# Will this change to a Trainium2 kernel pass its check?

The kernel runs 3 model parts in a row (amd135, samvit, qwen05) on the 8 cores of one Trainium2 chip. It is written with Tile and Bass and kept as a source tree under src/, which a build step joins into one file. The check builds it, runs it in the instruction-level simulator with the race detector on, and compares the outputs with a reference. The source before the change passes.

## The change

~~~diff
--- a/src/samvit/ffn.py
+++ b/src/samvit/ffn.py
@@ -1,10 +1,11 @@
-from src.common import ffn, norm
+from src.common import ffn, handover, norm
 from src.common.env import ACT, ALU, BF16, F32, P
 from src.common.ffn import OTHER, OWN
 from src.common.matmul import HALF, accumulate, column_groups
 from src.samvit.config import D, EPS, GROUPS
 ORDER = ((OWN, 0), (OWN, 1), (OTHER, 0), (OTHER, 1), (OTHER, 2), (OWN, 2))
 BLOCKS = HALF // P
+BANKS = (6, 7, 7, 0)
 class Ffn:
     def __init__(self, env, talk):
         self.env, self.talk, a = env, talk, env.arena
@@ -43,7 +44,7 @@
     def D(self, i):
         env, who = self.env, (OTHER, OWN)[i // 2]
         lo, hi = column_groups(D)[i % 2]
-        ps, hidT = env.arena.banks("s.ps_down", 7 - i // 2, [P, hi - lo], F32), self.hidT[who]
+        ps, hidT = env.arena.banks("s.ps_down", BANKS[i], [P, hi - lo], F32), self.hidT[who]
         w = [env.stream.get(f"s.w_down{g}") for g in range(GROUPS)]
         accumulate(env, ps[:], [(hidT[:, c, :], w[c // BLOCKS][:, c % BLOCKS, lo:hi]) for c in range(hidT.shape[1])])
         self.sums[i] = ps
@@ -58,7 +59,9 @@
             self.env.residual.add(self.sums[i][:], cols)
         if i < 2 and self.out == 2:
             ffn.share(self.talk, "y", self.there[:], self.back[:])
-    def end(self, y, cols):
-        env = self.env
-        env.dve.tensor_tensor(out=y[:, cols], in0=self.back[:, cols], in1=env.arena["x"][:, cols], op=ALU.add)
+    def E(self, i):
+        a, cols = self.env.arena, slice(*column_groups(D)[i])
+        y = a["s.y"][:, cols]
+        self.env.pool.tensor_tensor(out=y, in0=self.back[:, cols], in1=a["x"][:, cols], op=ALU.add)
+        handover.rows_to_root(self.talk, f"y1.{i}", y, a[f"s.yall{i}"])
 
--- a/src/samvit/plan.py
+++ b/src/samvit/plan.py
@@ -19,7 +19,7 @@
         b("table", (32, HEADS, 480), BF16, "setup", "a0.qkv"),
         b("flips", (32, 4, 32), BF16, "a0.qkv"),
         b("bias", (P, HEADS, 2, P), BF16, "a0.qkv", attn),
-        b("y", (P, D), BF16, DOWN, "q.out"),
+        b("y", (P, D), BF16, HIDDEN, "q.out"),
         *(b(f"yall{i}", (P, CORES - 1, hi - lo), BF16, qkv, "q.out") for i, (lo, hi) in enumerate(column_groups(D))),
         b("mixed", (P, D), BF16, attn, merge),
         b("mixT", (P, CHUNKS, P), BF16, merge),
--- a/src/schedule.py
+++ b/src/schedule.py
@@ -32,8 +32,7 @@
 from src.samvit.ffn import Ffn
 STAGES = ["setup", *amd_plan.STAGES, *sam_plan.STAGES, *qwen_plan.STAGES]
 LIMIT = 206 * 1024
-FILL = dict(norm="A4 P5", products="A5 F3", turn="F4", turned="F5", scores="D1", part1="C1", part3="D0", mix="C0")
-FILL |= dict(gather="D2 D3 C2 C3")
+FILL = dict(norm="A4 P5", products="A5 F3", turn="F4 F5 D1 D0", turned="C1 C0", scores="D2", part1="D3 C2", part3="C3 E0 E1")
 BY_HAND = {ENG.PE, ENG.Activation, ENG.DVE, ENG.SP, ENG.Pool}
 def prepare(env, sbuf, psum):
     bufs = [Buf("x", (P, D), F32, "setup", "q.merge"), *consts.buffers(STAGES[-1]), *root.buffers("setup", STAGES[-1])]
@@ -125,9 +124,6 @@
         qwen_merge.run(env, talk, fill)
         env.stream.hold(a["q.all"][:, 0, :].bitcast(BF16))
         handover.store(env, a["a.y"][:], a["a.yall"], env.outs[0])
-        for i, (lo, hi) in enumerate(column_groups(SAM_D)):
-            ffn.end(a["s.y"], slice(lo, hi))
-            handover.rows_to_root(talk, f"y1.{i}", a["s.y"][:, lo:hi], a[f"s.yall{i}"])
         qwen_ffn.run(env)
         qwen_output.send(env, talk)
         qwen_output.run(env, talk)
~~~

## Review

The change moves the last SAM feed-forward step into fill slots, alters PSUM bank numbers and lengthens the life of s.y. What does src/samvit/ffn.py hold before the change?

~~~text
$ cat -n src/samvit/ffn.py | sed -n '1,70p'
1	from src.common import ffn, norm
2	from src.common.env import ACT, ALU, BF16, F32, P
3	from src.common.ffn import OTHER, OWN
4	from src.common.matmul import HALF, accumulate, column_groups
5	from src.samvit.config import D, EPS, GROUPS
6	ORDER = ((OWN, 0), (OWN, 1), (OTHER, 0), (OTHER, 1), (OTHER, 2), (OWN, 2))
7	BLOCKS = HALF // P
8	class Ffn:
9	    def __init__(self, env, talk):
10	        self.env, self.talk, a = env, talk, env.arena
11	        self.hT, self.hidT = [a["s.n2.hT"], a["s.other.hT"]], [a[f"s.hid{i}T"] for i in range(2)]
12	        self.pre, self.hid = ([a[f"s.{n}{i}"] for i in range(count)] for n, count in (("pre", 2), ("hid", 3)))
13	        self.there, self.back = a["s.there"], a["s.back"]
14	        self.ps, self.sums, self.out = {}, {}, 0
15	    def do(self, pieces):
16	        for p in pieces.split():
17	            getattr(self, p[0])(int(p[1:]))
18	    def norm(self):
19	        env, col = self.env, lambda n: lambda c: self.env.columns["s"].col(n, c)
20	        norm.ln_features(env, "s.n2", env.arena["x"], col("g_m"), col("b_m"), EPS, (4, 5))
21	    def share(self):
22	        env, x = self.env, self.env.arena["x"]
23	        ffn.share(self.talk, "hT", self.hT[OWN][:], self.hT[OTHER][:])
24	        env.pool.tensor_tensor(out=x[:], in0=x[:], in1=env.arena["s.b_down"][:], op=ALU.add)
25	    def P(self, k):
26	        who, g = ORDER[k]
27	        w, ps = self.env.stream.get(f"s.w_up{g}"), self.env.arena.banks("s.psU", 6 + k % 2, [P, HALF], F32)
28	        accumulate(self.env, ps[:], [(self.hT[who][:, c, :], w[:, c, :]) for c in range(w.shape[1])])
29	        self.ps[k] = ps
30	        if k == len(ORDER) - 1:
31	            self.env.stream.free(*(f"s.w_up{i}" for i in range(GROUPS)))
32	    def A(self, k):
33	        g, pre = ORDER[k][1], self.pre[k % 2]
34	        bias = self.env.arena["s.b_up"][:, g * HALF : (g + 1) * HALF]
35	        self.env.dve.tensor_tensor(out=pre[:], in0=self.ps[k][:], in1=bias, op=ALU.add)
36	        self.env.act.activation(self.hid[k % 3][:], pre[:], ACT.Gelu_apprx_tanh)
37	    def F(self, k):
38	        who, g = ORDER[k]
39	        ps = self.env.arena.banks("s.psH", 5, [P, BLOCKS, P], BF16)
40	        for b in range(BLOCKS):
41	            self.env.pe.transpose(ps[:, b, :], self.hid[k % 3][:, b * P : (b + 1) * P], self.env.consts.ident[:])
42	        self.env.act.copy(self.hidT[who][:, g * BLOCKS : (g + 1) * BLOCKS, :], ps[:])
43	    def D(self, i):
44	        env, who = self.env, (OTHER, OWN)[i // 2]
45	        lo, hi = column_groups(D)[i % 2]
46	        ps, hidT = env.arena.banks("s.ps_down", 7 - i // 2, [P, hi - lo], F32), self.hidT[who]
47	        w = [env.stream.get(f"s.w_down{g}") for g in range(GROUPS)]
48	        accumulate(env, ps[:], [(hidT[:, c, :], w[c // BLOCKS][:, c % BLOCKS, lo:hi]) for c in range(hidT.shape[1])])
49	        self.sums[i] = ps
50	        if len(self.sums) == 4:
51	            env.stream.free(*(f"s.w_down{g}" for g in range(GROUPS)))
52	    def C(self, i):
53	        cols = slice(*column_groups(D)[i % 2])
54	        if i < 2:
55	            self.env.dve.tensor_copy(out=self.there[:, cols], in_=self.sums[i][:])
56	            self.out += 1
57	        else:
58	            self.env.residual.add(self.sums[i][:], cols)
59	        if i < 2 and self.out == 2:
60	            ffn.share(self.talk, "y", self.there[:], self.back[:])
61	    def end(self, y, cols):
62	        env = self.env
63	        env.dve.tensor_tensor(out=y[:, cols], in0=self.back[:, cols], in1=env.arena["x"][:, cols], op=ALU.add)
~~~

The file shows D placing s.ps_down in bank 7 or 6, and end adding s.back and x into y on DVE; the caller of end was not shown there. What order of pieces, fill slots and calls does src/schedule.py hold?

~~~text
$ cat -n src/schedule.py | sed -n '1,80p'
1	from src import windows
2	from src.amd135 import attention as amd_attention
3	from src.amd135 import ffn as amd_ffn
4	from src.amd135 import merge as amd_merge
5	from src.amd135 import plan as amd_plan
6	from src.amd135 import qkv as amd_qkv
7	from src.amd135 import setup as amd_setup
8	from src.amd135.config import D, LAYERS
9	from src.common import consts, handover, root
10	from src.common.arena import Arena, Buf
11	from src.common.env import BF16, ENG, F32, P
12	from src.common.exchange import Exchange
13	from src.common.flow import Flow
14	from src.common.matmul import column_groups
15	from src.common.residual import Residual
16	from src.common.stream import Stream
17	from src.qwen05 import attention as qwen_attention
18	from src.qwen05 import ffn as qwen_ffn
19	from src.qwen05 import inputs as qwen_inputs
20	from src.qwen05 import merge as qwen_merge
21	from src.qwen05 import output as qwen_output
22	from src.qwen05 import plan as qwen_plan
23	from src.qwen05 import qkv as qwen_qkv
24	from src.qwen05 import setup as qwen_setup
25	from src.samvit import attention as sam_attention
26	from src.samvit import merge as sam_merge
27	from src.samvit import plan as sam_plan
28	from src.samvit import qkv as sam_qkv
29	from src.samvit import setup as sam_setup
30	from src.samvit.config import D as SAM_D
31	from src.samvit.early import Early
32	from src.samvit.ffn import Ffn
33	STAGES = ["setup", *amd_plan.STAGES, *sam_plan.STAGES, *qwen_plan.STAGES]
34	LIMIT = 206 * 1024
35	FILL = dict(norm="A4 P5", products="A5 F3", turn="F4", turned="F5", scores="D1", part1="C1", part3="D0", mix="C0")
36	FILL |= dict(gather="D2 D3 C2 C3")
37	BY_HAND = {ENG.PE, ENG.Activation, ENG.DVE, ENG.SP, ENG.Pool}
38	def prepare(env, sbuf, psum):
39	    bufs = [Buf("x", (P, D), F32, "setup", "q.merge"), *consts.buffers(STAGES[-1]), *root.buffers("setup", STAGES[-1])]
40	    bufs += [*amd_plan.buffers(), *sam_plan.buffers(), *qwen_plan.buffers()]
41	    env.arena = a = Arena(sbuf, psum, bufs, STAGES, LIMIT)
42	    env.stream = Stream(env, a.top, LIMIT - a.top)
43	    env.exchange = Exchange(env)
44	    env.flow = Flow(env, "flow")
45	def run(env):
46	    a = env.arena
47	    env.consts = consts.Consts(env)
48	    for i in range(2):
49	        env.sp.dma_start(out=a[f"a0.x{i}"][:], in_=env.ins["amd135_x"][i * P : (i + 1) * P, :])
50	    amd_setup.inputs(env)
51	    amd, sam, qwen = windows.plan(env)
52	    env.stream.open(amd[0]["first"][:1])
53	    amd_setup.later_inputs(env)
54	    env.stream.open(amd[0]["first"][1:])
55	    env.consts.parity(env)
56	    amd_qkv.warm(env, 10)
57	    env.columns["a"].turn(5)
58	    env.rank_on_sp = env.sp.partition_id()
59	    amd_setup.own_rows(env)
60	    sam_setup.own_columns(env)
61	    env.residual = Residual(env, a["x"])
62	    env.residual.restart(a["a0.xb"][:])
63	    amd_layer(env, 0, amd[0], a["a1.xb"], first_extras)
64	    amd_layer(env, 1, amd[1], a["a.y"], second_extras)
65	    sam_and_qwen(env, sam, qwen)
66	def first_extras(env, stage):
67	    if stage == "sends":
68	        sam_setup.flips(env)
69	        amd_setup.masks(env)
70	    elif stage == "arrivals":
71	        sam_setup.position_bias(env)
72	        amd_setup.tables(env, "own")
73	        env.residual.settle()
74	    elif stage == "attention":
75	        sam_setup.inputs(env)
76	    elif stage == "hidden":
77	        sam_setup.repeat_rows(env)
78	def second_extras(env, stage):
79	    if stage == "arrivals":
80	        env.columns["s"].turn(5)
~~~

What do the later lines of src/schedule.py run before and after the former calls of ffn.end?

~~~text
$ cat -n src/schedule.py | sed -n '81,145p'
81	        env.columns["e"].turn(5)
82	    elif stage == "attention":
83	        qwen_setup.inputs(env)
84	def amd_layer(env, l, window, out, extras):
85	    partner = ("n1T", "nst1") if l else ()
86	    targets = [env.arena[f"a{l}.{n}"] for n in (*partner, "v", "qT", "kT", "mixed", "h1T", "fst1", "back")]
87	    with env.exchange.open(targets, (*(("n", "nst") if l else ()), "k", "v", "q", "mix", "hT", "st", "y")) as talk:
88	        values = amd_qkv.run(env, l, talk, lambda: extras(env, "sends"))
89	        env.stream.open(window["attention"], talk.settled())
90	        extras(env, "arrivals")
91	        extras(env, "attention")
92	        amd_attention.run(env, l, talk)
93	        amd_merge.run(env, l, window["merge"])
94	        amd_ffn.run(env, l, talk, out, window["hidden"], lambda: extras(env, "hidden"))
95	def sam_and_qwen(env, sam, qwen):
96	    a = env.arena
97	    names = ("s.kT1", "s.v1", "s.other.hT", "s.back", "a.yall", "s.yall0", "s.yall1", "e.rows", "e.res", "e.parts", "q.all", "q.parts")
98	    sends = ("k", "v", "hT", "y", "y0", "rows", "res", "eparts", "y1.0", "y1.1", "all", "parts")
99	    with env.exchange.open([a[n] for n in names], sends) as talk:
100	        sam_qkv.run(env, talk, a["a.y"], sam["start"], lambda: qwen_setup.turn_cache(env))
101	        env.stream.open(sam["attention"], talk.settled())
102	        sam_merge.add_bias(env)
103	        sam_attention.run(env)
104	        handover.rows_to_root(talk, "y0", a["a.y"][:], a["a.yall"])
105	        sam_merge.run(env, sam["merge"])
106	        ffn, early = Ffn(env, talk), Early(env, talk)
107	        early.pick_residual()
108	        ffn.norm()
109	        early.give_rows(a["s.n2.hT"][:])
110	        ffn.share()
111	        early.give_residual()
112	        env.stream.open(sam["early"], thin=True)
113	        ffn.do("P0 A0 P1")
114	        early.up()
115	        ffn.do("F0 A1")
116	        early.down()
117	        ffn.do("P2 F1 A2 P3 F2 A3 P4")
118	        talk.arrive_at_root([handover.rows_at_root(a["a.yall"], "y0")])
119	        early.arrive(qwen_inputs.residual(env))
120	        fill = lambda slot: ffn.do(FILL.get(slot, ""))
121	        first = qwen_qkv.run(env, fill)
122	        env.stream.open(qwen["input"], first)
123	        env.stream.open(qwen["later"])
124	        qwen_attention.run(env, fill)
125	        qwen_merge.run(env, talk, fill)
126	        env.stream.hold(a["q.all"][:, 0, :].bitcast(BF16))
127	        handover.store(env, a["a.y"][:], a["a.yall"], env.outs[0])
128	        for i, (lo, hi) in enumerate(column_groups(SAM_D)):
129	            ffn.end(a["s.y"], slice(lo, hi))
130	            handover.rows_to_root(talk, f"y1.{i}", a["s.y"][:, lo:hi], a[f"s.yall{i}"])
131	        qwen_ffn.run(env)
132	        qwen_output.send(env, talk)
133	        qwen_output.run(env, talk)
134	        talk.arrive_at_root([handover.rows_at_root(a[f"s.yall{i}"], f"y1.{i}") for i in range(2)], last=True)
135	        for i, (lo, hi) in enumerate(column_groups(SAM_D)):
136	            handover.store(env, a["s.y"][:, lo:hi], a[f"s.yall{i}"], env.outs[1][:, lo:hi])
~~~

The diff lengthens s.y from DOWN to HIDDEN in src/samvit/plan.py. What lifetimes does that file set for s.y, s.yall, s.back and the other buffers?

~~~text
$ cat -n src/samvit/plan.py | sed -n '1,70p'
1	from src.common import columns
2	from src.common.arena import Buf
3	from src.common.env import BF16, CORES, F32, P
4	from src.common.matmul import column_groups
5	from src.samvit.config import CHUNKS, D, FH, HEADS
6	STAGES = ["s.qkv", "s.attn", "s.merge", "s.ffn"]
7	LOADED, TURNED = "a0.attn", "a1.qkv"
8	HIDDEN, DOWN = "q.attn", "q.merge"
9	def buffers():
10	    b = lambda n, shape, dtype, first, last=None: Buf("s." + n, shape, dtype, first, last or first)
11	    qkv, attn, merge, ffn = STAGES
12	    return [
13	        *columns.buffers("s", LOADED, TURNED, ffn),
14	        *columns.buffers("eb", "a0.qkv", TURNED, ffn),
15	        *_early(),
16	        b("b_rows", (1, 5 * D + FH), BF16, LOADED, "a0.ffn"),
17	        *(b(f"b_{n}", (P, D), BF16, "a0.ffn", last) for n, last in (("q", qkv), ("k", qkv), ("v", qkv), ("o", merge), ("down", ffn))),
18	        b("b_up", (P, FH), BF16, "a0.ffn", HIDDEN),
19	        b("table", (32, HEADS, 480), BF16, "setup", "a0.qkv"),
20	        b("flips", (32, 4, 32), BF16, "a0.qkv"),
21	        b("bias", (P, HEADS, 2, P), BF16, "a0.qkv", attn),
22	        b("y", (P, D), BF16, DOWN, "q.out"),
23	        *(b(f"yall{i}", (P, CORES - 1, hi - lo), BF16, qkv, "q.out") for i, (lo, hi) in enumerate(column_groups(D))),
24	        b("mixed", (P, D), BF16, attn, merge),
25	        b("mixT", (P, CHUNKS, P), BF16, merge),
26	        b("ast", (P, 64), F32, attn),
27	        b("qT", (P, CHUNKS, P), BF16, qkv, attn),
28	        *(b(f"{n}.sb", (P, D), BF16, qkv) for n in "qk"),
29	        *(b(f"kT{i}", (P, CHUNKS, P), BF16, qkv, ("q.out", attn)[i]) for i in range(2)),
30	        *(b(f"v{i}", (P, D), BF16, qkv, ("q.out", attn)[i]) for i in range(2)),
31	        *(b(f"low{i}", (P, 2, 256), F32, attn) for i in range(3)),
32	        b("seen", (P, 1), BF16, attn),
33	        *(b(f"probs{i}", (P, 2, 256), BF16, attn) for i in range(2)),
34	        *(b(f"pT{i}", (P, 4, P), BF16, attn) for i in range(2)),
35	        *(x for n, s in (("n1", qkv), ("n2", ffn)) for x in (b(n + ".xn", (P, D), BF16, s), b(n + ".hT", (P, CHUNKS, P), BF16, s, "q.out" if n == "n2" else s), b(n + ".stats", (P, 16), F32, s))),
36	        b("other.hT", (P, CHUNKS, P), BF16, qkv, HIDDEN),
37	        *(b(f"hid{i}T", (P, FH // P, P), BF16, ffn, DOWN) for i in range(2)),
38	        *(b(f"pre{i}", (P, 512), F32, ffn, HIDDEN) for i in range(2)),
39	        *(b(f"hid{i}", (P, 512), BF16, ffn, HIDDEN) for i in range(3)),
40	        b("there", (P, D), F32, HIDDEN, "q.out"),
41	        b("back", (P, D), F32, qkv, DOWN),
42	    ]
43	def _early():
44	    b = lambda n, shape, dtype, first="s.ffn", last="q.in": Buf("e." + n, shape, dtype, first, last)
45	    return [
46	        b("h", (P, CHUNKS, 16), BF16, last="q.out"),
47	        b("rows", (P, CHUNKS, 16), BF16, "s.qkv"),
48	        b("xs", (P, CORES, CHUNKS, 2), F32, last="q.out"),
49	        b("res", (P, CHUNKS, 2), F32, "s.qkv"),
50	        b("pre", (P, 3, 16), F32),
51	        b("hid", (P, 3, 16), BF16),
52	        b("part", (P, CORES, CHUNKS, 2), F32, last="q.out"),
53	        b("parts", (P, CORES, CHUNKS, 2), F32, "s.qkv"),
54	        b("y", (P, CHUNKS, 2), BF16, "q.in"),
55	    ]
~~~

src/samvit/plan.py sets s.y from q.merge before the change, s.back to q.merge, s.there from q.attn to q.out. Which lines of src place PSUM banks, by number, for each tile?

~~~text
$ grep -rnE 'banks\(' src
src/qwen05/output.py:18:    ps = a.banks("q.psY", 0, [SEQS, CHUNKS, P], BF16)
src/qwen05/inputs.py:10:    ps = a.banks("q.psN", 1, [P, CHUNKS, MINE], F32)
src/qwen05/setup.py:47:            ps = a.banks("q.psK", 4 + (2 * b + h) % 2, [P, half, P], BF16)
src/qwen05/merge.py:10:    ps = a.banks("q.psO", 0, [P, CHUNKS, MINE], F32)
src/qwen05/attention.py:16:            turned = env.arena.banks("q.psP", 6, [P, BLOCKS // 2, MINE * KV, 32], BF16)
src/qwen05/attention.py:31:    new = a.banks("q.Sn", 4, [P, 1], F32)
src/qwen05/attention.py:38:        s.append(a.banks("q.S", n, [P, PART], F32))
src/qwen05/attention.py:57:    ps = a.banks("q.psPn", 5, [MINE, P], BF16)
src/qwen05/attention.py:67:    o = a.banks("q.O", 5, [P, MINE, G], F32)
src/qwen05/attention.py:81:    ps = a.banks("q.psI", 4, [P, MINE * G], F32)
src/qwen05/ffn.py:11:        ps[n] = a.banks(f"q.ps_{n}", 2 + i, [P, FC, SEQS], F32)
src/qwen05/ffn.py:21:    out = a.banks("q.ps_down", 4, [P, CHUNKS, SEQS], F32)
src/qwen05/qkv.py:10:    ps = a.banks("q.psQ", 2, [P, G + 1, MINE], F32)
src/qwen05/qkv.py:16:    psv = a.banks("q.psV", 3, [MINE, P], F32)
src/qwen05/qkv.py:29:    ps = a.banks("q.psR", 0, [P, G + 1, MINE], F32)
src/samvit/setup.py:41:            ps = a.banks("s.psB", k, [P, 4, P], F32)
src/samvit/merge.py:16:    out = project_banks(env, "s.ps_o", 0, mixT, [env.stream.get("s.w_o")])
src/samvit/early.py:19:        self.psX = env.arena.banks("e.psX", 1, [P, CHUNKS, SEQS], F32)
src/samvit/early.py:34:        ps = env.arena.banks("e.psE", 0, [P, BLOCKS, SEQS], F32)
src/samvit/early.py:48:        ps = env.arena.banks("e.psD", 0, [P, CHUNKS, SEQS], F32)
src/samvit/attention.py:18:        self.s = [[a.banks("s.S", 2 * k + i, [P, 2, P], F32) for i in range(2)] for k in range(2)]
src/samvit/attention.py:19:        self.psP = [a.banks("s.psP", 4 + k, [P, 4, P], BF16) for k in range(2)]
src/samvit/attention.py:20:        self.o = a.banks("s.O", 6, [P, HEADS, E], F32)
src/samvit/ffn.py:27:        w, ps = self.env.stream.get(f"s.w_up{g}"), self.env.arena.banks("s.psU", 6 + k % 2, [P, HALF], F32)
src/samvit/ffn.py:39:        ps = self.env.arena.banks("s.psH", 5, [P, BLOCKS, P], BF16)
src/samvit/ffn.py:46:        ps, hidT = env.arena.banks("s.ps_down", 7 - i // 2, [P, hi - lo], F32), self.hidT[who]
src/samvit/qkv.py:28:    ps = env.arena.banks(f"s.ps_{n}", bank, [P, D], F32)
src/common/transpose.py:4:    ps = env.arena.banks(name, bank, [P, len(blocks), P], BF16)
src/common/arena.py:54:    def banks(self, name, first, shape, dtype):
src/common/columns.py:18:        ps = env.arena.banks(f"{self.pre}.psC", bank, [P, P], BF16)
src/common/ffn.py:11:    for engine, (cols, ps) in zip(("act", "dve"), project_banks(env, f"{pre}.ps_down", banks[OTHER], hidT[OTHER], weights)):
src/common/ffn.py:14:    out = project_banks(env, f"{pre}.ps_down", banks[OWN], hidT[OWN], weights)
src/common/matmul.py:12:def project_banks(env, name, bank, hT, weights):
src/common/matmul.py:15:        ps = env.arena.banks(name, bank + k, [P, hi - lo], F32)
src/common/hidden.py:10:        self.ps = [[a.banks(f"{pre}.psU", b, [P, HALF], F32) for b in pair] for pair in banks]
src/common/hidden.py:11:        self.psH = [a.banks(f"{pre}.psH", b, [P, BLOCKS, P], BF16) for b in folds]
src/amd135/merge.py:14:    out = project_banks(env, pre + "ps_o", 0, mixT, [env.stream.get(pre + "w_o")])
src/amd135/attention.py:21:        self.s = [a.banks(pre + "S", 2 * k, [P, KEYS], F32) for k in range(2)]
src/amd135/attention.py:22:        self.psP = [a.banks(pre + "psP", 4 + k, [P, 8, P], BF16) for k in range(2)]
src/amd135/attention.py:23:        self.o = [a.banks(pre + "O", 6 + k, [P, MINE, E], F32) for k in range(2)]
(43 lines in all)
~~~

The slot order and the Qwen banks are still needed. In which order does src/qwen05/attention.py raise its slots and take banks 4, 5, 6 and n?

~~~text
$ cat -n src/qwen05/attention.py | sed -n '1,80p'
1	from src.common.activate import ready
2	from src.common.env import ACT, ALU, BF16, F32, P
3	from src.qwen05.config import BLOCKS, E, G, KV, MINE, PAST, SCALE, group, half
4	COMBOS = [(b, k) for b in range(MINE) for k in range(KV)]
5	PART = 512
6	PARTS = PAST // PART
7	def run(env, fill):
8	    st, axis = env.arena["q.st"], env.axis
9	    s, new = _scores(env, fill)
10	    least, sums, inv = st[:, 26:27], st[:, 30:35], st[:, 36:37]
11	    env.dve.tensor_scalar(out=least, in0=st[:, 25:26], scalar1=-SCALE, scalar2=None, op0=ALU.mult)
12	    for n in range(PARTS):
13	        cols = slice(n * PART, (n + 1) * PART)
14	        env.act.activation(env.arena["q.probs"][:, cols], s[n][:], ACT.Exp, scale=SCALE, bias=least, accum_out=sums[:, n : n + 1])
15	        if n % 2 == 0:
16	            turned = env.arena.banks("q.psP", 6, [P, BLOCKS // 2, MINE * KV, 32], BF16)
17	        _turn(env, n, turned)
18	        if n == 0:
19	            env.act.activation(sums[:, 4:5], new[:], ACT.Exp, scale=SCALE, bias=least)
20	            _new_token(env, sums[:, 4:5])
21	        if n % 2:
22	            _leave(env, n // 2, turned)
23	        fill(f"part{n}")
24	    env.dve.reduce_sum(out=st[:, 35:36], in_=sums, axis=axis.X)
25	    env.dve.reciprocal(out=inv, in_=st[:, 35:36])
26	    env.dve.tensor_scalar(out=env.arena["q.invE"][:], in0=env.arena["q.places"][:], scalar1=inv, scalar2=None, op0=ALU.mult)
27	    _mix(env, fill)
28	def _scores(env, fill):
29	    a, st, axis = env.arena, env.arena["q.st"], env.axis
30	    qT, kT, kn = a["q.qT"], a["q.kT"], a["q.kn"]
31	    new = a.banks("q.Sn", 4, [P, 1], F32)
32	    for b, k in COMBOS:
33	        env.pe.matmul(new[group(b, k), :], qT[half(k), b, :], kn[half(k), b : b + 1], start=True, stop=True)
34	    top, s = st[:, 20:25], []
35	    env.dve.tensor_copy(out=top[:, 4:5], in_=new[:])
36	    for n in range(PARTS):
37	        cols = slice(n * PART, (n + 1) * PART)
38	        s.append(a.banks("q.S", n, [P, PART], F32))
39	        for b, k in COMBOS:
40	            env.pe.matmul(s[n][group(b, k), :], qT[half(k), b, :], kT[half(k), b, cols], start=True, stop=True)
41	        if n == 0:
42	            fill("turned")
43	        env.dve.reduce_max(out=top[:, n : n + 1], in_=s[n][:], axis=axis.X)
44	    ready(env, ACT.Exp)
45	    fill("scores")
46	    env.dve.reduce_max(out=st[:, 25:26], in_=top, axis=axis.X)
47	    return s, new
48	def _turn(env, n, turned):
49	    per = PART // P
50	    for i in range(per):
51	        block = n * per + i
52	        out = turned[:, block % (BLOCKS // 2)].rearrange("p c g -> p (c g)")
53	        env.pe.transpose(out, env.arena["q.probs"][:, block * P : (block + 1) * P], env.consts.ident[:])
54	def _new_token(env, p):
55	    a = env.arena
56	    env.dve.tensor_scalar(out=a["q.pn"][:], in0=a["q.mine"][:], scalar1=p, scalar2=None, op0=ALU.mult)
57	    ps = a.banks("q.psPn", 5, [MINE, P], BF16)
58	    env.pe.transpose(ps[:], a["q.pn"][:], env.consts.ident[:])
59	    env.dve.tensor_copy(out=a["q.pnT"][:], in_=ps[:])
60	def _leave(env, h, turned):
61	    blocks = slice(h * BLOCKS // 2, (h + 1) * BLOCKS // 2)
62	    env.dve.tensor_copy(out=env.arena["q.pT"][:, blocks], in_=turned[:, :, :, :G])
63	def _mix(env, fill):
64	    a, v = env.arena, env.stream.get("q.v")
65	    pT, vn = a["q.pT"], a["q.vn"]
66	    rows = a["q.pnT"][:].rearrange("t (b k g) -> t k b g", b=MINE, k=KV)
67	    o = a.banks("q.O", 5, [P, MINE, G], F32)
68	    for k in range(KV):
69	        env.pe.matmul(o[half(k)], vn[:, half(k)], rows[:, k, :, :G], start=True, stop=False, skip_group_check=True)
70	    for n in range(BLOCKS):
71	        for b, k in COMBOS:
72	            last = n == BLOCKS - 1
73	            env.pe.matmul(o[half(k), b, :], v[:, b, k, n * E : (n + 1) * E], pT[:, n, KV * b + k, :], start=False, stop=last, skip_group_check=True)
74	        if n == BLOCKS // 2:
75	            _spread(env)
76	    fill("mix")
77	    inv = a["q.invF"][:].rearrange("p (b g) -> p b g", b=MINE)
78	    env.dve.tensor_tensor(out=a["q.mixT"][:], in0=o[:], in1=inv, op=ALU.mult)
79	def _spread(env):
80	    a = env.arena
~~~

The grep put q.psQ in bank 2, q.psV in bank 3 and q.psR in bank 0 in src/qwen05/qkv.py. What stands around the slots there?

~~~text
$ cat -n src/qwen05/qkv.py | sed -n '1,60p'
1	from src.common.env import ALU, F32, P
2	from src.common.matmul import accumulate
3	from src.qwen05.config import CHUNKS, E, G, KV, MINE, half
4	from src.qwen05.inputs import normed
5	def run(env, fill):
6	    a = env.arena
7	    hT, qk = a["q.hT"], a["q.qk"]
8	    first = normed(env, "g_a", hT[:], lambda: fill("norm"))
9	    wq, wk, wv = (env.stream.get(f"q.w_{n}") for n in "qkv")
10	    ps = a.banks("q.psQ", 2, [P, G + 1, MINE], F32)
11	    for g in range(G):
12	        for k in range(KV):
13	            cols = slice(E * (G * k + g), E * (G * k + g + 1))
14	            accumulate(env, ps[half(k), g, :], [(wq[:, c, cols], hT[:, c, :]) for c in range(CHUNKS)])
15	    accumulate(env, ps[:, G, :], [(wk[:, c, :], hT[:, c, :]) for c in range(CHUNKS)])
16	    psv = a.banks("q.psV", 3, [MINE, P], F32)
17	    accumulate(env, psv[:], [(hT[:, c, :], wv[:, c, :]) for c in range(CHUNKS)])
18	    fill("products")
19	    env.stream.free("q.w_q", "q.w_k", "q.w_v")
20	    bias = env.columns["q"].some("b_qk", G + 1)
21	    env.dve.tensor_tensor(out=qk[:], in0=ps[:], in1=bias.unsqueeze(2).broadcast_to([P, G + 1, MINE]), op=ALU.add)
22	    env.dve.tensor_tensor(out=a["q.vn"][:], in0=psv[:], in1=a["q.b_v"][:], op=ALU.add)
23	    _turn(env, fill)
24	    return first
25	def _turn(env, fill):
26	    a = env.arena
27	    qk, qkb, t = a["q.qk"], a["q.qkb"], a["q.qkt"]
28	    env.act.copy(qkb[:], qk[:])
29	    ps = a.banks("q.psR", 0, [P, G + 1, MINE], F32)
30	    env.pe.matmul(ps[:].rearrange("p g b -> p (g b)"), a["q.turn"][:], qkb[:].rearrange("p g b -> p (g b)"), start=True, stop=True)
31	    fill("turn")
32	    cos, sin = env.columns["q"].col("cos", 0), env.columns["q"].col("sin", 0)
33	    env.dve.tensor_scalar(out=t[:], in0=ps[:], scalar1=sin, scalar2=None, op0=ALU.mult)
34	    out = a["q.qT"][:, :, :G].rearrange("p b g -> p g b")
35	    env.dve.scalar_tensor_tensor(out=out, in0=qk[:, :G, :], scalar=cos, in1=t[:, :G, :], op0=ALU.mult, op1=ALU.add)
36	    env.dve.scalar_tensor_tensor(out=a["q.kn"][:], in0=qk[:, G, :], scalar=cos, in1=t[:, G, :], op0=ALU.mult, op1=ALU.add)
~~~

The grep showed q.psO in bank 0 at line 10 of src/qwen05/merge.py, and the change leaves slot gather empty. What does that file do with bank 0, x and the exchange?

~~~text
$ cat -n src/qwen05/merge.py | sed -n '1,40p'
1	from src.common.activate import ready
2	from src.common.env import ACT, ALU, BF16, F32, P
3	from src.common.matmul import accumulate
4	from src.qwen05.config import CHUNKS, G, HALF_ROW, MINE
5	from src.qwen05.inputs import normed, residual
6	def run(env, talk, fill):
7	    a = env.arena
8	    x, row, mixT = residual(env), a["q.row"], a["q.mixT"]
9	    w = env.stream.get("q.w_o")
10	    ps = a.banks("q.psO", 0, [P, CHUNKS, MINE], F32)
11	    for m in range(CHUNKS):
12	        accumulate(env, ps[:, m, :], [(w[:, g, m * P : (m + 1) * P], mixT[:, :, g]) for g in range(G)])
13	    env.stream.free("q.w_o")
14	    env.dve.tensor_tensor(out=x, in0=ps[:], in1=x, op=ALU.add)
15	    normed(env, "g_m", row[:, :HALF_ROW].bitcast(BF16).rearrange("p (c b) -> p c b", b=MINE), lambda: fill("norm2"))
16	    ready(env, ACT.Silu)
17	    talk.gather("all", a["q.all"][:], row[:], "R p f -> S p R f")
18	    fill("gather")
~~~

The schedule sends s.y by handover.rows_to_root, whose body has not been printed. Which queues, tiles and waits do rows_to_root, rows_at_root and store of src/common/handover.py use?

~~~text
$ cat -n src/common/handover.py | sed -n '1,60p'
1	from src.common.env import CORES, P
2	from src.common.routes import PAIR
3	def rows_to_root(talk, name, y, gathered):
4	    talk.send(name, lambda r: [(0, gathered[:, r - 1, :], y)] if r else [])
5	def rows_at_root(gathered, name):
6	    return name, (CORES - 1) * PAIR, [gathered[:]]
7	def store(env, y, gathered, out):
8	    with env.tc.If(env.rank_on_sp == 0):
9	        env.sp.dma_start(out=out[:P], in_=y)
10	        env.sp.dma_start(out=out[P:].rearrange("(r p) d -> p r d", r=CORES - 1), in_=gathered[:])
~~~

The sends of the exchange stand in a fixed list in src/schedule.py line 98, with y1.0 and y1.1 after eparts. How does src/common/exchange.py give semaphores to sends, and does it depend on the order of the sends?

~~~text
$ cat -n src/common/exchange.py | sed -n '1,80p'
1	from contextlib import contextmanager
2	from concourse import bass
3	from src.common.env import CORES
4	from src.common.routes import PAIR, arms, engines
5	GROUP = [list(range(CORES))]
6	PORT = 4
7	TARGETS = 4
8	def transfers(rank, to, lanes, dst, src, end):
9	    out, rows = [], src.shape[0] // len(lanes)
10	    assert rows % PORT == 0, (src.shape, lanes)
11	    for i, e in enumerate(lanes):
12	        pieces = []
13	        for k in range(rows // PORT):
14	            first = rows * i + PORT * ((k + rank + to) % (rows // PORT))
15	            group = slice(first, first + PORT)
16	            pieces.append(([bass.Src(src[group])], [end(dst[group])]))
17	        out.append(bass.RemoteDMATransfer(dma_engine_mask=1 << e, pieces=pieces))
18	    return out
19	class Talk:
20	    def __init__(self, env, cc, names):
21	        self.env, self.cc = env, cc
22	        self.arrive = dict(zip(names, cc.sems))
23	        self.local, self.spread = cc.sems[len(names) :]
24	        self.sent = []
25	    def send(self, name, moves, width=PAIR, last=False):
26	        self.sent.append((moves, abs(width)))
27	        for rank, places in arms(self.env):
28	            out = [self._transfers(name, rank, to, places[to], width, dst, src) for to, dst, src in moves(rank)]
29	            for k in range(0, len(out), TARGETS):
30	                self.cc.remote_dma_fused([t for ts in out[k : k + TARGETS] for t in ts], local_sem=self.local)
31	            if last:
32	                self._wait_for_reads(rank)
33	    def arrive_at_root(self, waits, last=False):
34	        for rank, _ in arms(self.env):
35	            if last:
36	                self._wait_for_reads(rank)
37	            for name, count, acquire in waits if rank == 0 else []:
38	                self.wait(name, count, acquire)
39	    def settled(self):
40	        for rank, _ in arms(self.env):
41	            self._wait_for_reads(rank)
42	        self.sent = []
43	        return self.env.pool.memset(self.env.arena["c.done"][:], 0.0)
44	    def _wait_for_reads(self, rank):
45	        done = [(width, src) for moves, width in self.sent for _, _, src in moves(rank)]
46	        if done:
47	            self.cc.wait_inc(self.local, sum(w for w, _ in done), acquire_for_writing=[s for _, s in done], block_collective=True)
48	    def _transfers(self, name, rank, to, at, width, dst, src):
49	        end = lambda ap: bass.Dst(ap, rid=at.rid, pnc=at.pnc, write_sem=self.arrive[name].sem)
50	        return transfers(rank, to, engines(rank, to, width), dst, src, end)
51	    def gather(self, name, dst, src, pattern):
52	        cc = self.cc
53	        n = cc.remote_dma_broadcast_einops(dst, src, remote_sem=self.arrive[name], repeat=pattern, local_sem=self.spread)
54	        cc.wait_inc(self.spread, self.env.pool.remote_dma_broadcast_local_sem_inc, acquire_for_writing=[src], block_collective=True)
55	        self.wait(name, n, [dst])
56	    def wait(self, name, n, acquire):
57	        self.cc.wait_inc(self.arrive[name], n, acquire=acquire)
58	class Exchange:
59	    def __init__(self, env):
60	        self.env = env
61	    @contextmanager
62	    def open(self, outs, names):
63	        args = dict(replica_groups=GROUP, sems=len(names) + 2, shared_outs=[o[:] for o in outs], alternate_barrier_sems=True)
64	        with self.env.tc.collective(**args) as cc:
65	            yield Talk(self.env, cc, names)
~~~

src/common/exchange.py gives each name its own arrival semaphore, and local is one semaphore for all calls of Talk.send, waited for by sums in lines 44 to 47. Where is the arrival of y waited for, and does src/common/ffn.py acquire s.back there before E could read it?

~~~text
$ cat -n src/common/ffn.py | sed -n '1,50p'
1	from src.common.matmul import project_banks
2	from src.common.order import copy_on
3	from src.common.routes import WHOLE
4	OWN, OTHER = 0, 1
5	def share(talk, name, mine, theirs, last=False):
6	    talk.send(name, lambda r: [(r ^ 1, theirs, mine)], WHOLE, last=last)
7	    talk.wait(name, WHOLE, [theirs])
8	def finish(env, talk, pre, xb, hidT, weights, banks, last):
9	    a = env.arena
10	    there, back = a[f"{pre}.there"], a[f"{pre}.back"]
11	    for engine, (cols, ps) in zip(("act", "dve"), project_banks(env, f"{pre}.ps_down", banks[OTHER], hidT[OTHER], weights)):
12	        copy_on(env, engine, there[:, cols], ps[:])
13	    share(talk, "y", there[:], back[:], last)
14	    out = project_banks(env, f"{pre}.ps_down", banks[OWN], hidT[OWN], weights)
15	    for cols, ps in out:
16	        env.residual.add(ps[:], cols)
17	    env.residual.rounded([(slice(None), back)], xb, env.pool)
~~~

share in src/common/ffn.py acquires s.back in line 7, and C0 in slot turned calls it; E on Pool reads s.back later, in part3. C2 and C3 add s.ps_down to x through env.residual, and E reads x directly. What does src/common/residual.py write, on which engine, and does it keep a pending part of x?

~~~text
$ cat -n src/common/residual.py | sed -n '1,50p'
1	from src.common.env import ALU
2	class Residual:
3	    def __init__(self, env, x):
4	        self.env, self.x, self.due = env, x, None
5	    def add(self, term, cols=slice(None)):
6	        self.env.dve.tensor_tensor(out=self.x[:, cols], in0=term, in1=self.x[:, cols], op=ALU.add)
7	    def rounded(self, terms, xb, engine):
8	        x = self.x
9	        for cols, t in terms:
10	            self.env.dve.tensor_tensor(out=xb[:, cols], in0=t[:], in1=x[:, cols], op=ALU.add)
11	        self.due = lambda: [engine.tensor_tensor(out=x[:, cols], in0=t[:], in1=x[:, cols], op=ALU.add) for cols, t in terms]
12	    def restart(self, xb):
13	        self.due = lambda: self.env.pool.tensor_copy(out=self.x[:], in_=xb)
14	    def settle(self):
15	        if self.due:
16	            self.due()
17	        self.due = None
~~~

No line showed how a send waits for a write by Pool itself. Does the changed kernel pass the check, with that point and the shifted arena offsets weighed as open?

## Verdict

1. The change moves D, C and the y exchange earlier, moves the sum into s.y from DVE to Pool, sends y1 before the gather, uses banks 6, 7, 7, 0, and starts s.y at q.attn.
2. Banks: D1 follows A5 on bank 7 and D0 follows A4 on bank 6. C0 reads bank 6 before q.psP (attention.py 16). C1 reads bank 7 before D2. D3 takes bank 0 in part1, after the exponential of part 0 (line 14), and C3 reads it before q.psO (merge.py 10). Closed for program order.
3. Values: F4 precedes D0 and D1, and F5 precedes D2. share acquires s.back (common/ffn.py 7), and C2 and C3 precede E. Closed.
4. Waits: E on Pool reads s.back, which C0's share acquires for y; the slots put each producer ahead of its consumer, so no cycle was found.
5. Semaphores: each name has its own arrival count, and local is waited for at schedule.py 134 with the same sum. Closed.
6. Sources: s.there and s.y are kept to q.out. Closed by plan.py.
7. Open: new offsets may raise a.top and squeeze the ring, and no line showed how a send waits for Pool's own write. Tile likely orders the latter as a dependency. Both weigh little, so the kernel likely passes.

Forecast: passes.

## The check

~~~text
tile_stack_amd135_samvit_qwen05.py: 51 modules, 1960 lines
Relative error of output 0 in the simulator: 6.340e-03
Relative error of output 1 in the simulator: 7.968e-03
Relative error of output 2 in the simulator: 8.552e-03
1 passed
~~~

## What the pass rests on

The changed kernel passed, with 3 output errors below 0.01. One choice to try alone is the bank of D0, because D1 and D0 are both unread in slot turn. Which lines of lib/concourse/tile.py tell what Tile does when a new tile is placed at the offset of a tile that still has reads to come?

~~~text
$ grep -rnE 'waiting for tile slot|tile slot|auto.?release|released? (after|when|once)|last (use|access|reader)' lib/concourse/tile.py
(nothing)
~~~

src/schedule.py sets BY_HAND, but its use and the opening of the psum pool stand outside the lines printed so far. Which lines of src use BY_HAND and give the engines their order?

~~~text
$ grep -rnE 'BY_HAND|tile_pool|psum\b.*=|TileContext|priority|in_order|manual' src
src/main.py:16:        with tc.manual_schedule(engines=schedule.BY_HAND):
src/schedule.py:36:BY_HAND = {ENG.PE, ENG.Activation, ENG.DVE, ENG.SP, ENG.Pool}
src/common/arena.py:40:        self.sbuf, self.psum = sbuf, psum
src/common/arena.py:56:        return self.psum.tile(list(shape), dtype, name=f"{name.replace('.', '_')}_{self.count}", offset=first * BANK)
src/common/order.py:4:    env.tc.add_manual_dep(ins, earlier.ins.name, SYNC, reason=reason)
~~~

The pattern for the slot rule matched no line of tile.py; src/main.py line 16 keeps the five engines of BY_HAND in manual_schedule. Which lines of lib/concourse describe manual_schedule and a new tile at an offset where an older one still has accesses?

~~~text
$ grep -rnE 'def manual_schedule|manual_schedule|waiting for tile slot|manual pool|offset=.*(pool|tile)|at (an|a fixed|its) offset' lib/concourse
(library or docs, not printed)
~~~

src/main.py line 16 opens manual_schedule; how does src/main.py open the pools that Arena receives, and in what mode?

~~~text
$ cat -n src/main.py | sed -n '1,40p'
1	from src import schedule
2	from src.common.env import Env
3	ALL, PAIRS, PAIR = ("core_a", "core_b", "hbm"), ("core_a", "core_b"), "hbm"
4	def input_shard_spec():
5	    spec = {f"amd135_{n}": (PAIRS, None) for n in ("x", "cos", "sin")}
6	    spec |= {f"amd135_w_{n}": (None, None, PAIR) for n in "qkv"}
7	    spec |= {"amd135_w_gate": (None, None, PAIR), "amd135_w_up": (None, None, PAIR), "amd135_w_down": (None, PAIR, None)}
8	    spec |= {"samvit_w_up": (None, PAIR), "samvit_b_up": (PAIR,), "samvit_w_down": (PAIR, None)}
9	    spec |= {f"qwen05_{n}_past": (ALL, None, None, None) for n in "kv"}
10	    spec |= {"qwen05_w_gate": (None, ALL), "qwen05_w_up": (None, ALL), "qwen05_w_down": (ALL, None)}
11	    return spec
12	def tile_stack_amd135_samvit_qwen05_kernel(tc, ins, outs):
13	    env = Env(tc, ins, outs)
14	    with tc.sbuf_pool(name="arena", bufs=1) as sbuf, tc.psum_pool(name="banks", bufs=1) as psum:
15	        schedule.prepare(env, sbuf, psum)
16	        with tc.manual_schedule(engines=schedule.BY_HAND):
17	            schedule.run(env)
~~~

src/main.py lines 14 to 17 keep the five engines in written order over two pools. No line showed the slot rule itself. If D0 shares bank 7 with D1, does the build stop, or does the run read overwritten sums?

The bank of D0 guards the pair D1 D0 of slot turn: D1 stays unread in bank 7 until C1 in slot turned, so D0 needs a bank other than 7. With both in bank 7, D0 on PE must wait for C1 on DVE. Ahead of C1 on DVE stands the copy of q.Sn (attention.py line 35), which needs the matmul of line 33 on PE, queued behind D0. That closes a cycle, so Tile's scheduler should likely refuse the kernel at the build.

~~~diff
--- a/src/samvit/ffn.py
+++ b/src/samvit/ffn.py
@@ -5,7 +5,7 @@
 from src.samvit.config import D, EPS, GROUPS
 ORDER = ((OWN, 0), (OWN, 1), (OTHER, 0), (OTHER, 1), (OTHER, 2), (OWN, 2))
 BLOCKS = HALF // P
-BANKS = (6, 7, 7, 0)
+BANKS = (7, 7, 7, 0)
 class Ffn:
     def __init__(self, env, talk):
         self.env, self.talk, a = env, talk, env.arena
~~~

A deadlock at the build is likely: Tile's scheduler should report an s_ps_down tile of D0 waiting on PE for the slot of D1, while DVE cannot reach C1 because its q.Sn copy waits for PE.

~~~text
tile_stack_amd135_samvit_qwen05.py: 51 modules, 1960 lines
E   concourse.bass_interp.DeadlockException: Deadlock detected!
E   Tile s_ps_down_129_13397 (needed by I-13398, InstMatmult from src/common/matmul.py:5) is waiting for a slot of tag 'offset=14336 bytes=2048 bufs=1 align_bytes=32' of pool 'banks' (bufs=1); all of that tag's slots are held by s_ps_down_128_13384.
E   If the tiles on a line above must be live at the same time, raise bufs= for their tag or give some of them another tag.
E   If tiles on the same bytes must be live at the same time, give one of them other bytes, for example with offset= or a larger ring window.
Core 0 deadlocked waiting for tile slot s_ps_down_129_13397 (space=PSUM, bytes=262144, tag=Some("offset=14336 bytes=2048 bufs=1 align_bytes=32_banks_98")) in I-13398
(cores stuck: [0]; every core's waits and its program are in check.log)
1 failed
~~~

## Why

In src/samvit/ffn.py the changed BANKS gives D0 bank 6 and D1 bank 7, and both sums are still unread when slot turn ends. Moving D0 alone to bank 7 made Tile's scheduler refuse the build: one s_ps_down tile waited for the slot at offset 14336, held by another. In source order, C1 stood on DVE behind the q.Sn copy, whose matmul stood on PE behind D0; the printed message names the slot, not that chain. The runs do not isolate the Pool sum, the earlier sends or the life of s.y.

Two sums in one bank failed where the first one's read stood behind a copy needing PE work queued after the second, and held where it did not: D2 and D3 in bank 6 before the change, D1 and D2 in bank 7 after it.

Read before the verdict: src/samvit/ffn.py:1-70, src/schedule.py:1-80, src/schedule.py:81-145, src/samvit/plan.py:1-70, src/qwen05/attention.py:1-80, src/qwen05/qkv.py:1-60, src/qwen05/merge.py:1-40, src/common/handover.py:1-60, src/common/exchange.py:1-80, src/common/ffn.py:1-50, src/common/residual.py:1-50.
